# Will this change to a Trainium2 kernel pass its check?

The kernel runs 3 model parts in a row (unet, mamba780, pythia1b) on the 8 cores of one Trainium2 chip. It is written with Tile and Bass and kept as a source tree under src/, which a build step joins into one file. The check builds it, runs it in the instruction-level simulator with the race detector on, and compares the outputs with a reference. The source before the change passes.

## The change

~~~diff
--- a/src/common/kit.py
+++ b/src/common/kit.py
@@ -17,7 +17,7 @@
         self.pe, self.act, self.dve, self.pool = (tc.alloc_semaphore(f"{n}_at") for n in ("pe", "act", "dve", "pool"))
         self.par = [tc.alloc_semaphore(f"par{i}") for i in range(5)]
         self.ring = [tc.alloc_semaphore(f"ring{i}") for i in range(RING)]
-        self.sent, self.gone, self.settled = (tc.alloc_semaphore(n) for n in ("sent", "gone", "settled"))
+        self.sent, self.gone, self.rows, self.settled = (tc.alloc_semaphore(n) for n in ("sent", "gone", "rows", "settled"))
         self.recv = [tc.alloc_semaphore(f"recv{i}", fresh=True) for i in range(LANES)]
         self.credit = [tc.alloc_semaphore(f"credit{i}", fresh=True) for i in range(4)]
 def whole(tensor):
--- a/src/mamba/block.py
+++ b/src/mamba/block.py
@@ -14,10 +14,11 @@
     n = ssd.chunk(kit, n, 1, first)
     n = out.run(kit, n, 2, 7)
     n = ssd.values(kit, n, 1)
-    for b in (0, 1, 3):
-        n = handover.block(kit, n, b, (1, 2))
+    n = handover.block(kit, n, 0, (1, 2))
+    n = handover.block(kit, n, 1, (1, 2))
+    n = handover.block(kit, n, 3, (1, 2))
     g.wait_ge(s.act, n.act)
     exchange.grant(kit, 3, [m["Z0"], m["Z1"]])
     exchange.grant(kit, 0, [m["GP"]])
-    return n
+    return out.run(kit, n, 0, 0)
 
--- a/src/pythia/attn.py
+++ b/src/pythia/attn.py
@@ -9,7 +9,7 @@
         pe.wait_ge(s.ring[load % 8], 16 * (load // 8 + 1))
     pe.wait_ge(s.par[4], 16 * PARAM_LOADS)
     for t in range(16):
-        pe.wait_ge(s.dve, ready - 15 + t)
+        pe.wait_ge(s.dve, ready)
         g = slice(32 * (t % 4), 32 * (t % 4) + 32)
         for ps, a, b in halves:
             pe.matmul(ps[g], m["hA"][:, t], m["pqkv"][:, t, a:b], start=t < 4, stop=t >= 12 and t % 4 != 0)
@@ -72,7 +72,7 @@
 def softmax(kit, n):
     nc, m, s = kit.nc, kit.m, kit.s
     v, sx, p = nc.vector, m["sx"], m["pr"][:, 0:129]
-    v.wait_ge(s.dve, n.dve - 1)
+    v.wait_ge(s.dve, n.dve)
     v.tensor_reduce(sx[:, 0:1], m["sall"][:, 0:129], AX.X, ALU.max, negate=True).then_inc(s.dve)
     v.wait_ge(s.dve, n.dve + 1)
     v.tensor_scalar_mul(sx[:, 1:2], sx[:, 0:1], 0.0625).then_inc(s.dve)
--- a/src/pythia/block.py
+++ b/src/pythia/block.py
@@ -1,30 +1,29 @@
 from src.mamba import out, ssd
 from src.pythia import attn, ffn, final, norm
 def project(kit, n):
-    ready, decayed = n.dve + 24, []
+    ready, decayed = n.dve + 12, []
     def decays(kit, n):
         decayed.append(ssd.decays(kit, n, 2))
         return decayed[0]
     n = norm.run(kit, n, decays)
     n = ssd.links(kit, n, 2, decayed[0].act)
     n = attn.project(kit, n, ready)
-    return ffn.up(kit, n, ready + 16), n
+    return ffn.up(kit, n, ready + 4), n
 def attend(kit, n, qkv, values):
     up = n
     n = ssd.quadratic(kit, n, 2, values, qkv.dve)
     inside = n.pe
     n = attn.combine(kit, n, qkv.act, qkv.dve)
     combined = n.dve
+    n = ffn.hidden(kit, n, up.act, up.dve)
+    hid = n.act - 1
     n = ssd.gated(kit, n, 2, inside)
     gated = n.dve
     n = attn.scores(kit, n, combined)
     scored = n.pe
+    n = attn.turn(kit, n, scored)
+    n = attn.softmax(kit, n)
     n = ssd.turned(kit, n, 2, gated)
-    n = attn.turn(kit, n, scored)
-    n = ffn.hidden(kit, n, up.act, up.dve)
-    hid = n.act - 1
-    n = attn.softmax(kit, n)
-    n = out.run(kit, n, 0, 0)
     ffn.down(kit, hid)
     n = attn.weighted(kit, n)
     n = attn.values(kit, n, n.dve)
--- a/src/pythia/ffn.py
+++ b/src/pythia/ffn.py
@@ -7,7 +7,7 @@
     for load in range(UP, UP + 4):
         pe.wait_ge(s.ring[load % 8], 16 * (load // 8 + 1))
     for t in range(16):
-        pe.wait_ge(s.dve, ready - 15 + t)
+        pe.wait_ge(s.dve, ready)
         g = slice(32 * (t % 4), 32 * (t % 4) + 32)
         for i in range(2):
             mm = pe.matmul(kit.ps[(3, 7)[i]][g], m["hM"][:, t], m["pup"][:, t, 512 * i : 512 * i + 512], start=t < 4, stop=t >= 12)
--- a/src/pythia/final.py
+++ b/src/pythia/final.py
@@ -1,4 +1,5 @@
 from src.common import exchange
+from src.common import pe as pe_warm
 from src.common.kit import ALU
 from src.pythia.config import FIRST
 def send(kit, n):
@@ -13,6 +14,7 @@
     ps = kit.ps[5][:, 0:384].rearrange("p (c t) -> p c t", c=16)
     for lo, hi in ((0, 12), (12, 16)):
         pe.matmul(ps[:, lo:hi], m["identb"], m["xs"][:, lo % 12 : lo % 12 + hi - lo, FIRST:], start=lo == 0, stop=False)
+    pe_warm.warm(kit, 4, 10)
     pe.wait_ge(s.recv[0], 128)
     for r in range(8):
         mm = pe.matmul(kit.ps[5][:, 0:384], m["identb"], m["GP"][:, r], start=False, stop=r == 7)
--- a/src/pythia/norm.py
+++ b/src/pythia/norm.py
@@ -47,7 +47,6 @@
             pe.wait_ge(s.pool, n.pool + 1)
         else:
             pe.wait_ge(s.dve, n.dve + 5)
-        pe_warm.warm(kit, 5, 6)
         mm = pe.matmul(rows[:, i], st[:, col : col + 1].to_broadcast([32, 128]), m["identf"][R, R], start=True, stop=True)
     mm.then_inc(s.pe)
     v.wait_ge(s.act, n.act + 1)
@@ -56,10 +55,13 @@
     v.wait_ge(s.dve, n.dve + 7)
     v.tensor_tensor(m["xh"], m["xh"], rows[:, 1:2].to_broadcast([128, 12, 32]), ALU.mult).then_inc(s.dve)
     v.wait_ge(s.dve, n.dve + 8)
-    for name, gain, shift in (("hA", GA, BA), ("hM", GM, BM)):
-        for t in range(16):
-            g, b = (m["pp"][:, i + t : i + t + 1] for i in (gain, shift))
-            v.tensor_scalar(m[name][:, t], m["xh"][:, t % 12], g, b, ALU.mult, ALU.add).then_inc(s.dve)
-    pe_warm.warm(kit, 5, 8)
-    return then._replace(pe=then.pe + 1, dve=n.dve + 40, pool=n.pool + 1)
+    for k, (name, gain, shift) in enumerate((("hA", GA, BA), ("hM", GM, BM))):
+        for lo, hi in ((0, 12), (12, 16)):
+            x, width = m["xh"][:, lo % 12 : lo % 12 + hi - lo], hi - lo
+            g, b = (m["pp"][:, i + lo : i + hi].unsqueeze(2).to_broadcast([128, width, 32]) for i in (gain, shift))
+            v.tensor_tensor(m["xgain"][:, lo:hi], x, g, ALU.mult).then_inc(s.dve)
+            v.wait_ge(s.dve, n.dve + 9 + 4 * k + lo // 6)
+            v.tensor_tensor(m[name][:, lo:hi], m["xgain"][:, lo:hi], b, ALU.add).then_inc(s.dve)
+    pe_warm.warm(kit, 5, 4)
+    return then._replace(pe=then.pe + 1, dve=n.dve + 16, pool=n.pool + 1)
 
--- a/src/pythia/plan.py
+++ b/src/pythia/plan.py
@@ -20,6 +20,7 @@
     ("xs", 192704, (128, 12, 32), BF16, P_LN, P_END),
     ("hA", 68800, (128, 16, 32), BF16, P_LN, P_QKV),
     ("hM", 69824, (128, 16, 32), BF16, P_LN, P_FF),
+    ("xgain", 40960, (128, 16, 32), F32, P_LN, P_LN),
     ("lst", 211968, (128, 32), F32, P_LN, P_LN),
     ("qkvp", 199616, (128, 3, 256), BF16, P_QKV, P_QKV),
     ("rt", 59392, (128, 4, 2, 32), F32, P_QKV, P_QKV),
--- a/src/schedule.py
+++ b/src/schedule.py
@@ -37,8 +37,10 @@
     return cache.turn(kit, n, range(6), (2, 6))
 def settle(kit, n):
     g, s = kit.nc.gpsimd, kit.s
-    for lane, count in ((6, 64), (5, 64), (7, 16), (0, 128)):
+    for lane, count in ((5, 64), (6, 64), (7, 16)):
         g.wait_ge(s.recv[lane], count)
+        g.sem_inc(s.rows, 1)
+    g.wait_ge(s.recv[0], 128)
     g.wait_ge(s.sent, n.sent)
     g.wait_ge(s.gone, 16 * GRANTS)
     for i in range(8):
@@ -60,7 +62,7 @@
             stream.hold(kit, s.pe, n.pe - proj.PE_END + group)
             at = pythia_weights.rest(kit, name, at)
         n = block.scan(kit, n)
-        values = n.pool - 4
+        values = n.pool - 5
         rows = n
         n, qkv = pythia_block.project(kit, n)
         stream.hold(kit, s.pe, qkv.pe)
@@ -71,9 +73,11 @@
         done[s.pool, rows.pool] = [m["y0n"]]
         done[s.act, n.act] = done[s.dve, n.dve] = [m["orow"]]
         done[s.pool, n.pool] = []
-        done[s.settled, 1] = [ap for name, ap in m.items() if name not in ("y0n", "orow")] + kit.ps
+        for i, b in enumerate((2, 0, 1)):
+            done[s.rows, i + 1] = [m[f"Z{b}"]]
+        done[s.settled, 1] = [ap for name, ap in m.items() if name not in ("y0n", "orow", "Z0", "Z1", "Z2")] + kit.ps
     handover.store(kit)
-    for b in range(3):
+    for b in (2, 0, 1):
         out.store(kit, b)
     kit.nc.sync.dma_start(out=kit.outs[2], in_=m["orow"])
 
--- a/src/unet/attn.py
+++ b/src/unet/attn.py
@@ -2,85 +2,86 @@
 from src.common import exchange
 from src.common.kit import ACT, ALU, AX, N
 from src.unet.config import BK, BQ, BV, WK, WQ, WV
-PE_AT, ACT_AT, DVE_AT = (8, 12, 17, 22, 26), (8, 11, 15, 19, 21), (6, 12, 18, 24, 28)
 PE_END, ACT_END, DVE_END = 31, 24, 32
-S_AT = (4, 7, 11, 15, 20)
-O_AT = (12, 17, 22, 26, 30)
-M_AT = (15 + 1, 20 + 1, 25, 29, 31)
-MOUT_AT = (15, 19, 21, 23, 24)
-P_AT = (3, 4, 7, 8, 10, 11, 13, 14, 17, 18)
-MAX_AT = (2, 3, 4, 5, 8, 9, 14, 15, 20, 21)
-def scores(kit, n, b):
-    nc, m, s = kit.nc, kit.m, kit.s
-    for h in range(2):
-        rows = slice(64 * h, 64 * h + 64)
-        mm = nc.tensor.matmul(kit.ps[(2 + h, 6 + h)[b % 2]], m["q"][rows, 128 * b : 128 * b + 128], m["km"][rows, b // 4], start=True, stop=True)
-    mm.then_inc(s.pe)
+S_AT, T_AT = (4, 6, 8, 10, 13), (11, 15, 19, 23, 27)
+O_AT, M_AT = (14, 18, 22, 26, 30), (17, 21, 25, 29, 31)
+P_AT = (3, 4, 6, 7, 9, 10, 11, 12, 14, 15)
+TOUT_ACT, MOUT_AT = (13, 16, 18, 20, 22), (17, 19, 21, 23, 24)
+MAX_AT = (2, 3, 4, 5, 6, 7, 9, 10, 12, 13)
+TOUT_DVE, OOUT_AT = (11, 17, 21, 25, 29), (16, 20, 24, 28, 32)
+def banks(b):
+    return (6, 7) if b % 2 else (2, 3)
 def project_pe(kit, n):
     nc, m, s = kit.nc, kit.m, kit.s
     pe = nc.tensor
     def weights(first):
         for load in range(first, first + 3):
             pe.wait_ge(s.ring[load % 8], 16 * (load // 8 + 1))
-    def tiles(bank, w, lo, rhs, width):
+    def tiles(bank, w, lo, rhs, width, first=False):
         for t in range(10):
-            if bank == 0:
+            if first:
                 pe.wait_ge(s.dve, n.dve - 9 + t)
             mm = pe.matmul(kit.ps[bank][:, 0:width], m[w][:, t, lo : lo + 128], rhs(t), start=t == 0, stop=t == 9)
         mm.then_inc(s.pe)
-    def values(b):
-        for t in range(10):
-            ps = kit.ps[6 + b // 2][:, 256 * (b % 2) : 256 * (b % 2) + 256]
-            mm = pe.matmul(ps, m["hp"][:, t, 2 + 128 * b : 130 + 128 * b], m["wv"][:, t], start=t == 0, stop=t == 9)
-        return mm
+    def values(i):
+        for b in (2 * i, 2 * i + 1):
+            for t in range(10):
+                ps = kit.ps[4 + i][:, 256 * (b % 2) : 256 * (b % 2) + 256]
+                mm = pe.matmul(ps, m["hp"][:, t, 2 + 128 * b : 130 + 128 * b], m["wv"][:, t], start=t == 0, stop=t == 9)
+        mm.then_inc(s.pe)
     h = lambda t: m["hp"][:, t, 2:514]
     weights(WK)
     pe.wait_ge(s.act, n.act)
-    tiles(0, "wk", 0, h, 512)
+    tiles(0, "wk", 0, h, 512, True)
     weights(WQ)
     tiles(1, "wq", 0, h, 512)
     weights(WV)
     weights(WV + 3)
     values(0)
-    values(1).then_inc(s.pe)
     pe.wait_ge(s.act, n.act + 1)
     pe.wait_ge(s.dve, n.dve + 1)
     scores(kit, n, 0)
-    values(2)
-    values(3).then_inc(s.pe)
+    values(1)
+    scores(kit, n, 1)
     weights(WK + 3)
-    tiles(4, "wk", 128, h, 512)
-    pe.wait_ge(s.act, n.act + 5)
-    scores(kit, n, 1)
+    tiles(0, "wk", 128, h, 512)
+    pe.wait_ge(s.act, n.act + P_AT[1])
+    scores(kit, n, 2)
     weights(WQ + 3)
     pe.wait_ge(s.pool, n.pool + 2)
-    tiles(5, "wq", 128, lambda t: m["hx"][:, t], 128)
+    tiles(1, "wq", 128, lambda t: m["hx"][:, t], 128)
+    pe.wait_ge(s.act, n.act + P_AT[3])
+    scores(kit, n, 3)
+def scores(kit, n, b):
+    nc, m, s = kit.nc, kit.m, kit.s
+    for h in range(2):
+        rows = slice(64 * h, 64 * h + 64)
+        mm = nc.tensor.matmul(kit.ps[banks(b)[h]], m["q"][rows, 128 * b : 128 * b + 128], m["km"][rows, b // 4], start=True, stop=True)
+    mm.then_inc(s.pe)
 def attend_pe(kit, n):
     nc, m, s = kit.nc, kit.m, kit.s
     pe = nc.tensor
     def turn_mix(b):
-        pe.wait_ge(s.dve, n.dve + DVE_AT[b] + (6 if b < 3 else 4))
+        pe.wait_ge(s.dve, n.dve + OOUT_AT[b])
         pe.transpose(kit.psb(4 + b % 2)[:, 512:640], m["mixn"][:, b], m["identb"]).then_inc(s.pe)
     for b in range(5):
         for h in range(2):
             pe.wait_ge(s.act, n.act + P_AT[2 * b + h])
-            if b:
-                pe.wait_ge(*((s.dve, n.dve + DVE_AT[b - 1] + 1) if h else (s.act, n.act + ACT_AT[b - 1] + 1)))
+            if h:
+                pe.wait_ge(s.dve, n.dve + (TOUT_DVE[b - 1] if b else 8))
+            else:
+                pe.wait_ge(s.act, n.act + (TOUT_ACT[b - 1] if b else 8))
             for r in range(4):
                 part = slice(128 * r, 128 * r + 128)
-                mm = pe.transpose(kit.psb(h)[:, part], m["p"][:, (2 * b + h) % 4, part], m["identb"])
+                mm = pe.transpose(kit.psb(h)[:, part], m["p"][:, 2 * b + h, part], m["identb"])
             mm.then_inc(s.pe)
-        if b < 3:
-            pe.wait_ge(s.act, n.act + P_AT[2 * b + 1])
-            if b == 2:
-                pe.wait_ge(s.dve, n.dve + 6)
-            scores(kit, n, b + 2)
-        if b:
+        if b == 0:
+            pe.wait_ge(s.act, n.act + P_AT[5])
+            scores(kit, n, 4)
+        else:
             turn_mix(b - 1)
-        if b == 1:
-            pe.wait_ge(s.dve, n.dve + 6)
         for h in range(2):
-            pe.wait_ge(*((s.dve, n.dve + DVE_AT[b] + 1) if h else (s.act, n.act + ACT_AT[b] + 1)))
+            pe.wait_ge(*((s.dve, n.dve + TOUT_DVE[b]) if h else (s.act, n.act + TOUT_ACT[b])))
             lo = 128 * (b // 4) + 64 * h
             for r in range(4):
                 lhs = m["pT"][:, (2 * b + h) % 4, 128 * r : 128 * r + 128]
@@ -92,16 +93,15 @@
     a = nc.scalar
     def key(i, group):
         a.wait_ge(s.pe, n.pe + group)
-        a.activation(m["km"][:, i], kit.ps[4 * i], ACT.Identity, bias=m["po"][:, BK, i : i + 1]).then_inc(s.act)
+        a.activation(m["km"][:, i], kit.ps[0], ACT.Identity, bias=m["po"][:, BK, i : i + 1]).then_inc(s.act)
     def value(i, group):
         a.wait_ge(s.pe, n.pe + group)
-        a.copy(m["va"][:, 2 * i : 2 * i + 2].rearrange("p b c -> p (b c)"), kit.ps[6 + i]).then_inc(s.act)
+        a.copy(m["va"][:, 2 * i : 2 * i + 2].rearrange("p b c -> p (b c)"), kit.ps[4 + i]).then_inc(s.act)
     def exps(b):
-        for h in range(2):
-            u = 2 * b + h
+        sm = m["smax"]
+        for u in (2 * b, 2 * b + 1):
             a.wait_ge(s.dve, n.dve + MAX_AT[u])
-            sm = m["smax"]
-            a.activation(m["p"][:, u % 4], kit.ps[(2 + h, 6 + h)[b % 2]], ACT.Exp, bias=sm[:, u : u + 1], accum_out=sm[:, 10 + u : 11 + u]).then_inc(s.act)
+            a.activation(m["p"][:, u], kit.ps[banks(b)[u % 2]], ACT.Exp, bias=sm[:, u : u + 1], accum_out=sm[:, 10 + u : 11 + u]).then_inc(s.act)
     def mixed(b):
         a.wait_ge(s.pe, n.pe + M_AT[b])
         a.activation(m["hs"][:, 128 * b : 128 * b + 128], kit.psb(4 + b % 2)[:, 512:640], ACT.Identity, bias=m["po"][:, BV, b // 4 : b // 4 + 1]).then_inc(s.act)
@@ -109,15 +109,17 @@
     value(0, 3)
     exps(0)
     value(1, 5)
-    key(1, 6)
     exps(1)
+    key(1, 7)
+    exps(2)
+    exps(3)
     a.wait_ge(s.sent, n.sent)
     for b in range(5):
-        a.wait_ge(s.pe, n.pe + PE_AT[b] + 1)
+        a.wait_ge(s.pe, n.pe + T_AT[b])
         a.copy(m["pT"][:, 2 * b % 4], kit.psb(0)[:, 0:512]).then_inc(s.act)
-        if b < 3:
-            exps(b + 2)
-        if b:
+        if b == 0:
+            exps(4)
+        else:
             mixed(b - 1)
     mixed(4)
 def run_dve(kit, n):
@@ -126,25 +128,25 @@
     def query(i, group):
         v.wait_ge(s.pe, n.pe + group)
         width = (512, 128)[i]
-        v.tensor_scalar(m["q"][:, 512 * i : 512 * i + width], kit.ps[(1, 5)[i]][:, 0:width], m["po"][:, BQ, i : i + 1], 0.125, ALU.add, ALU.mult).then_inc(s.dve)
+        v.tensor_scalar(m["q"][:, 512 * i : 512 * i + width], kit.ps[1][:, 0:width], m["po"][:, BQ, i : i + 1], 0.125, ALU.add, ALU.mult).then_inc(s.dve)
     def maxima(b):
         v.wait_ge(s.pe, n.pe + S_AT[b])
         for h in range(2):
             u = 2 * b + h
-            v.tensor_reduce(sm[:, u : u + 1], kit.ps[(2 + h, 6 + h)[b % 2]], AX.X, ALU.max, negate=True).then_inc(s.dve)
+            v.tensor_reduce(sm[:, u : u + 1], kit.ps[banks(b)[h]], AX.X, ALU.max, negate=True).then_inc(s.dve)
     query(0, 2)
-    maxima(0)
-    maxima(1)
-    query(1, 8)
+    for b in range(3):
+        maxima(b)
+    query(1, 9)
+    maxima(3)
     for b in range(5):
-        at = n.dve + DVE_AT[b] + (3 if b < 3 else 1)
-        v.wait_ge(s.pe, n.pe + PE_AT[b] + 2)
+        v.wait_ge(s.pe, n.pe + T_AT[b] + 1)
         v.tensor_copy(m["pT"][:, (2 * b + 1) % 4], kit.psb(1)[:, 0:512]).then_inc(s.dve)
-        if b < 3:
-            maxima(b + 2)
+        if b == 0:
+            maxima(4)
         v.wait_ge(s.pe, n.pe + O_AT[b])
         v.reciprocal(sm[:, 20 + 2 * b : 22 + 2 * b], sm[:, 10 + 2 * b : 12 + 2 * b]).then_inc(s.dve)
-        v.wait_ge(s.dve, at + 1)
+        v.wait_ge(s.dve, n.dve + OOUT_AT[b] - 2)
         for h in range(2):
             cols = slice(64 * h, 64 * h + 64)
             v.tensor_scalar_mul(m["mixn"][:, b, cols], kit.ps[4 + b % 2][:, cols], sm[:, 20 + 2 * b + h : 21 + 2 * b + h]).then_inc(s.dve)
@@ -155,7 +157,7 @@
     exchange.grant(kit, 1, [m["Gm"]])
     for lo in (0, 5):
         g.tensor_copy(m["hx"][:, lo : lo + 5], m["hp"][:, lo : lo + 5, bass.ds(block * 128 + 2, 128)]).then_inc(s.pool)
-    g.wait_ge(s.pe, n.pe + 8)
+    g.wait_ge(s.pe, n.pe + 9)
     exchange.grant(kit, 2, [m["G0"]])
     g.wait_ge(s.credit[1], 16)
     for lane, (b, lo, hi) in enumerate(((1, 0, 256), (3, 256, 512), (4, 512, 640)), 2):
--- a/src/unet/plan.py
+++ b/src/unet/plan.py
@@ -4,7 +4,7 @@
 ROWS = [
     ("c1", 0, (128, 30, 160), BF16, U_IN, U_C1),
     ("c2", 9600, (128, 30, 160), BF16, U_IN, U_C2),
-    ("G", 19200, (128, 10, 512), BF16, U_IN, U_QKV),
+    ("G", 19200, (128, 10, 512), BF16, U_IN, U_C2),
     ("wq", 30720, (128, 10, 256), BF16, U_IN, U_QKV),
     ("wk", 35840, (128, 10, 256), BF16, U_IN, U_QKV),
     ("wv", 40960, (128, 10, 256), BF16, U_IN, U_QKV),
@@ -34,7 +34,7 @@
     ("q", 0, (128, 640), BF16, U_QKV, U_AT),
     ("km", 1280, (128, 2, 512), BF16, U_QKV, U_AT),
     ("va", 3328, (128, 4, 256), BF16, U_QKV, U_AT),
-    ("p", 5376, (128, 4, 512), BF16, U_AT, U_AT),
+    ("p", 15360, (128, 10, 512), BF16, U_AT, U_AT),
     ("pT", 9472, (128, 4, 512), BF16, U_AT, U_AT),
     ("mixn", 13568, (128, 5, 128), BF16, U_AT, U_O),
     ("smax", 14848, (128, 40), F32, U_AT, U_AT),
~~~

## Review

The diff's hunk in src/pythia/block.py reorders attend and moves out.run(kit, n, 0, 0) into src/mamba/block.py. In which order do project and attend issue their calls before the change, and which counters do they hand on to ssd, ffn and attn?

~~~text
$ cat -n src/pythia/block.py | sed -n '1,60p'
1	from src.mamba import out, ssd
2	from src.pythia import attn, ffn, final, norm
3	def project(kit, n):
4	    ready, decayed = n.dve + 24, []
5	    def decays(kit, n):
6	        decayed.append(ssd.decays(kit, n, 2))
7	        return decayed[0]
8	    n = norm.run(kit, n, decays)
9	    n = ssd.links(kit, n, 2, decayed[0].act)
10	    n = attn.project(kit, n, ready)
11	    return ffn.up(kit, n, ready + 16), n
12	def attend(kit, n, qkv, values):
13	    up = n
14	    n = ssd.quadratic(kit, n, 2, values, qkv.dve)
15	    inside = n.pe
16	    n = attn.combine(kit, n, qkv.act, qkv.dve)
17	    combined = n.dve
18	    n = ssd.gated(kit, n, 2, inside)
19	    gated = n.dve
20	    n = attn.scores(kit, n, combined)
21	    scored = n.pe
22	    n = ssd.turned(kit, n, 2, gated)
23	    n = attn.turn(kit, n, scored)
24	    n = ffn.hidden(kit, n, up.act, up.dve)
25	    hid = n.act - 1
26	    n = attn.softmax(kit, n)
27	    n = out.run(kit, n, 0, 0)
28	    ffn.down(kit, hid)
29	    n = attn.weighted(kit, n)
30	    n = attn.values(kit, n, n.dve)
31	    n = ffn.attended(kit, n, n.dve)
32	    n = final.send(kit, n)
33	    n = out.run(kit, n, 1, 0)
34	    return final.finish(kit, n)
~~~

The order is quadratic, combine, gated, scores, turned, turn, hidden, softmax, out.run(0, 0), with gated handed to ssd.turned and up.act, up.dve to ffn.hidden. The diff moves turned behind softmax and hidden before gated. Which banks, tiles and waits do ssd.quadratic, gated and turned use, and what does ssd do for the values count of block.scan?

~~~text
$ cat -n src/mamba/ssd.py | sed -n '1,80p'
1	from src.common import exchange
2	from src.common.arena import F32
3	from src.common.kit import ACT, ALU
4	from src.mamba import proj
5	from src.mamba.config import ORDER
6	LANE = {2: 3, 0: 4, 1: 2}
7	INSIDE, BEFORE, DECAY, TURNED = (0, 5, 0), (3, None, 2), (None, (1, 2), (1, 2)), (4, 4, 3)
8	def wide(col):
9	    return col.unsqueeze(2).to_broadcast([128, 6, 64])
10	def heads(ap):
11	    return ap.rearrange("p (h e) -> p h e", h=6)
12	def states(kit, n):
13	    nc, m, s = kit.nc, kit.m, kit.s
14	    v = nc.vector
15	    nc.tensor.wait_ge(s.act, n.act)
16	    nc.tensor.wait_ge(s.dve, n.dve)
17	    for b in range(2):
18	        mm = nc.tensor.matmul(kit.ps[6 + b][:, 0:384], m["pn"][:, b], m["vde"][:, b], start=True, stop=True)
19	    mm.then_inc(s.pe)
20	    v.wait_ge(s.pe, n.pe + 1)
21	    v.tensor_tensor(heads(m["t1"]), heads(kit.ps[6][:, 0:384]), wide(m["ec"][:, 1]), ALU.mult).then_inc(s.dve)
22	    v.wait_ge(s.dve, n.dve + 1)
23	    v.tensor_tensor(m["H"][:, 1], m["t1"], kit.ps[7][:, 0:384], ALU.add).then_inc(s.dve)
24	    nc.scalar.wait_ge(s.dve, n.dve + 1)
25	    nc.scalar.copy(m["H"][:, 0], kit.ps[6][:, 0:384]).then_inc(s.act)
26	    return n._replace(pe=n.pe + 1, act=n.act + 1, dve=n.dve + 2)
27	def values(kit, n, b):
28	    g, m, s = kit.nc.gpsimd, kit.m, kit.s
29	    g.tensor_tensor(heads(m["vdt"][:, b]), heads(m["vT"][:, b]), wide(m["dt"][:, b]), ALU.mult).then_inc(s.pool)
30	    proj.skip(kit, b, slice(0, 384), 0, 6)
31	    return n._replace(pool=n.pool + 2)
32	def decays(kit, n, i):
33	    s, b = kit.s, ORDER[i]
34	    kit.nc.tensor.wait_ge(s.act, n.act)
35	    kit.nc.tensor.wait_ge(s.dve, n.dve)
36	    proj.decays(kit, DECAY[i], b)
37	    kit.nc.scalar.wait_ge(s.dve, n.dve)
38	    proj.fades(kit, n, b, (1, 2), DECAY[i])
39	    return n._replace(pe=n.pe + 2, act=n.act + 6)
40	def links(kit, n, i, act):
41	    proj.links(kit, ORDER[i], i % 2, act - 6)
42	    return n._replace(dve=n.dve + 6)
43	def quadratic(kit, n, i, values_at, links_at):
44	    nc, m, s = kit.nc, kit.m, kit.s
45	    pe, b = nc.tensor, ORDER[i]
46	    inside = kit.ps[INSIDE[i]][:, 0:384]
47	    pe.wait_ge(s.pool, values_at)
48	    pe.wait_ge(s.dve, links_at)
49	    pe.matmul(inside, m["identb"], m["vs"][:, b], start=True, stop=False)
50	    for h in range(6):
51	        part = slice(64 * h, 64 * h + 64)
52	        mm = pe.matmul(inside[:, part], m["lk"][:, i % 2, h], m["vdt"][:, b, part], start=False, stop=h == 5)
53	    mm.then_inc(s.pe)
54	    if b:
55	        pe.matmul(kit.ps[BEFORE[i]][:, 0:384], m["uS"][:, 4, 128 * b : 128 * b + 128], m["H"][:, b - 1], start=True, stop=True).then_inc(s.pe)
56	    return n._replace(pe=n.pe + (2 if b else 1))
57	def gated(kit, n, i, group):
58	    v, m, s = kit.nc.vector, kit.m, kit.s
59	    b = ORDER[i]
60	    inside = kit.ps[INSIDE[i]][:, 0:384]
61	    v.wait_ge(s.pe, group)
62	    if b:
63	        v.tensor_tensor(heads(m["t1"]), heads(kit.ps[BEFORE[i]][:, 0:384]), wide(m["elr"][:, b]), ALU.mult).then_inc(s.dve)
64	        v.wait_ge(s.dve, n.dve + 1)
65	        v.tensor_tensor(m["t1"], m["t1"], inside, ALU.add).then_inc(s.dve)
66	        v.wait_ge(s.dve, n.dve + 2)
67	        v.tensor_tensor(m["yb"], m["t1"], m["sz"][:, b], ALU.mult).then_inc(s.dve)
68	    else:
69	        v.tensor_tensor(m["yb"], inside, m["sz"][:, b], ALU.mult).then_inc(s.dve)
70	    return n._replace(dve=n.dve + (3 if b else 1))
71	def turned(kit, n, i, gated_at):
72	    nc, m, s = kit.nc, kit.m, kit.s
73	    pe, v, g, b = nc.tensor, nc.vector, nc.gpsimd, ORDER[i]
74	    ys = m["ys"][:, i]
75	    nc.scalar.wait_ge(s.dve, gated_at)
76	    nc.scalar.activation(m["t1"], m["yb"], ACT.Square, accum_out=ys[:, 384:386].bitcast(F32)).then_inc(s.act)
77	    pe.wait_ge(s.dve, gated_at)
78	    ps = kit.psb(TURNED[i])
79	    for k in range(3):
80	        mm = pe.transpose(ps[:, 128 * k : 128 * k + 128], m["yb"][:, k::3], m["identb"])
~~~

The lines show quadratic using INSIDE[2]=0 and BEFORE[2]=2, turned writing psb(TURNED[2]=3), and values incrementing s.pool twice per call. The diff's ffn.up also writes bank 3. How does turned end, and what does it send and increment?

~~~text
$ cat -n src/mamba/ssd.py | sed -n '71,130p'
71	def turned(kit, n, i, gated_at):
72	    nc, m, s = kit.nc, kit.m, kit.s
73	    pe, v, g, b = nc.tensor, nc.vector, nc.gpsimd, ORDER[i]
74	    ys = m["ys"][:, i]
75	    nc.scalar.wait_ge(s.dve, gated_at)
76	    nc.scalar.activation(m["t1"], m["yb"], ACT.Square, accum_out=ys[:, 384:386].bitcast(F32)).then_inc(s.act)
77	    pe.wait_ge(s.dve, gated_at)
78	    ps = kit.psb(TURNED[i])
79	    for k in range(3):
80	        mm = pe.transpose(ps[:, 128 * k : 128 * k + 128], m["yb"][:, k::3], m["identb"])
81	    mm.then_inc(s.pe)
82	    v.wait_ge(s.pe, n.pe + 1)
83	    for k in range(3):
84	        part = slice(128 * k, 128 * k + 128)
85	        v.tensor_scalar_mul(ys[:, part], ps[:, part], m["gob"][:, k : k + 1]).then_inc(s.dve)
86	    g.wait_ge(s.credit[1], 32)
87	    g.wait_ge(s.act, n.act + 1)
88	    g.wait_ge(s.dve, n.dve + 3)
89	    exchange.send(kit, LANE[b], m[f"Y{b}"].bitcast(F32), ys[:, 0:386].bitcast(F32))
90	    return n._replace(pe=n.pe + 1, act=n.act + 1, dve=n.dve + 3, sent=n.sent + 16)
91	def chunk(kit, n, i, values_at):
92	    if i:
93	        n = decays(kit, n, i)
94	        n = links(kit, n, i, n.act)
95	    n = quadratic(kit, n, i, values_at, n.dve)
96	    n = gated(kit, n, i, n.pe)
97	    return turned(kit, n, i, n.dve)
~~~

Line 7 and lines 43 to 70 of src/mamba/ssd.py gave the banks of the third unit in quadratic, gated and turned as 0, 2 and 3. The diff's hunk in src/pythia/ffn.py writes banks 3 and 7 in up, and hidden is now issued before gated. Which counts do hidden and down wait on and return, and which banks do they read and write?

~~~text
$ cat -n src/pythia/ffn.py | sed -n '1,60p'
1	from src.common.kit import ACT, ALU
2	from src.pythia.config import BU, DOWN, FIRST, OUT, UP
3	BANKS = (1, 2, 3, 7)
4	def up(kit, n, ready):
5	    nc, m, s = kit.nc, kit.m, kit.s
6	    pe = nc.tensor
7	    for load in range(UP, UP + 4):
8	        pe.wait_ge(s.ring[load % 8], 16 * (load // 8 + 1))
9	    for t in range(16):
10	        pe.wait_ge(s.dve, ready - 15 + t)
11	        g = slice(32 * (t % 4), 32 * (t % 4) + 32)
12	        for i in range(2):
13	            mm = pe.matmul(kit.ps[(3, 7)[i]][g], m["hM"][:, t], m["pup"][:, t, 512 * i : 512 * i + 512], start=t < 4, stop=t >= 12)
14	    mm.then_inc(s.pe)
15	    nc.vector.wait_ge(s.pe, n.pe + 1)
16	    nc.vector.tensor_copy(m["upS"][:, 0:512], kit.ps[3]).then_inc(s.dve)
17	    nc.scalar.wait_ge(s.pe, n.pe + 1)
18	    nc.scalar.copy(m["upS"][:, 512:1024], kit.ps[7]).then_inc(s.act)
19	    return n._replace(pe=n.pe + 1, act=n.act + 1, dve=n.dve + 1)
20	def hidden(kit, n, act, dve):
21	    nc, m, s = kit.nc, kit.m, kit.s
22	    ps = kit.ps[1][:, 0:256]
23	    nc.tensor.wait_ge(s.act, act)
24	    nc.tensor.wait_ge(s.dve, dve)
25	    for k in range(8):
26	        mm = nc.tensor.matmul(ps[:, 32 * k : 32 * k + 32], m["upS"][:, 128 * k : 128 * k + 128], m["sel4b"], start=True, stop=True)
27	    mm.then_inc(s.pe)
28	    bias = m["pp"][:, BU : BU + 8].unsqueeze(2).to_broadcast([128, 8, 32])
29	    nc.vector.wait_ge(s.pe, n.pe + 1)
30	    nc.vector.tensor_tensor(m["pre"], ps.rearrange("p (k t) -> p k t", k=8), bias, ALU.add).then_inc(s.dve)
31	    nc.scalar.wait_ge(s.dve, n.dve + 1)
32	    nc.scalar.activation(m["hid"], m["pre"], ACT.Gelu_apprx_tanh).then_inc(s.act)
33	    nc.scalar.activation(m["sx"][:, 4:5], m["mhalf"][0:32], ACT.Exp).then_inc(s.act)
34	    return n._replace(pe=n.pe + 1, act=n.act + 2, dve=n.dve + 1)
35	def product(kit, i, lhs, rhs, last):
36	    g = slice(32 * (i % 4), 32 * (i % 4) + 32)
37	    for k, bank in enumerate(BANKS):
38	        mm = kit.nc.tensor.matmul(kit.ps[bank][g], lhs, rhs[:, 512 * k : 512 * k + 512], start=i < 4, stop=last)
39	    return mm
40	def down(kit, act):
41	    pe, m, s = kit.nc.tensor, kit.m, kit.s
42	    for load in range(DOWN, DOWN + 4):
43	        pe.wait_ge(s.ring[load % 8], 16 * (load // 8 + 1))
44	    pe.wait_ge(s.act, act)
45	    rows = [m[name][:, k] for name, count in (("pdA", 2), ("pdB", 1), ("pdC", 2), ("pdD", 3)) for k in range(count)]
46	    for k in range(8):
47	        product(kit, k, m["hid"][:, k], rows[k], k in (6, 7))
48	def attended(kit, n, dve):
49	    nc, m, s = kit.nc, kit.m, kit.s
50	    pe = nc.tensor
51	    pe.wait_ge(s.ring[OUT % 8], 16 * (OUT // 8 + 1))
52	    pe.wait_ge(s.dve, dve)
53	    for e in range(2):
54	        mm = product(kit, 8 + e, m["mixT"][:, e], m["pwo"][:, e], True)
55	    mm.then_inc(s.pe)
56	    for k, bank in enumerate(BANKS):
57	        out = m["dsb"][:, 512 * k : 512 * k + 512]
58	        engine = (nc.vector, nc.scalar)[k % 2]
59	        engine.wait_ge(s.pe, n.pe + 1)
60	        (nc.scalar.copy(out, kit.ps[bank]).then_inc(s.act) if k % 2 else nc.vector.tensor_copy(out, kit.ps[bank]).then_inc(s.dve))
~~~

ffn.down waits for ring loads and the hid count at lines 42 to 44 and then writes banks 1, 2, 3 and 7, whereas turned reads psb(3) on the vector engine at lines 83 to 85 of ssd.py. The diff takes out.run(0, 0) away from between them. What did out.run wait for on the tensor engine?

~~~text
$ cat -n src/mamba/out.py | sed -n '1,50p'
1	from src.common import exchange
2	from src.common.kit import ALU, AX
3	from src.common.arena import F32
4	from src.mamba.config import COLS, EPS, WO
5	from src.mamba.ssd import LANE
6	GATHERED = {2: 32, 0: 32, 1: 144}
7	ZLANE = {2: 5, 0: 6, 1: 7}
8	def run(kit, n, b, bank):
9	    nc, m, s = kit.nc, kit.m, kit.s
10	    v, pe, g = nc.vector, nc.tensor, nc.gpsimd
11	    Y, r, ps = m[f"Y{b}"], m["mrs"][:, b], kit.ps[bank][:, 0:COLS]
12	    v.wait_ge(s.recv[LANE[b]], GATHERED[b])
13	    sums = Y[:, :, 384:386].bitcast(F32).rearrange("p r one -> p (r one)")
14	    v.tensor_reduce(r[:, 0:1], sums, AX.X, ALU.add).then_inc(s.dve)
15	    v.wait_ge(s.dve, n.dve + 1)
16	    v.tensor_scalar(r[:, 0:1], r[:, 0:1], 1.0 / 3072.0, EPS, ALU.mult, ALU.add).then_inc(s.dve)
17	    g.wait_ge(s.dve, n.dve + 2)
18	    g.tensor_tensor(r[:, 1:2], r[:, 0:1], m["mhalf"], ALU.pow).then_inc(s.pool)
19	    pe.wait_ge(s.recv[LANE[b]], GATHERED[b])
20	    pe.wait_ge(s.ring[WO % 8], 16 * (WO // 8 + 1))
21	    pe.wait_ge(s.dve, n.dve)
22	    pe.wait_ge(s.act, n.act)
23	    for k in range(24):
24	        lhs = Y[:, k // 3, 128 * (k % 3) : 128 * (k % 3) + 128]
25	        mm = pe.matmul(ps, lhs, m["mwo"][:, k], start=k == 0, stop=k == 23)
26	    mm.then_inc(s.pe)
27	    v.wait_ge(s.pool, n.pool + 1)
28	    v.wait_ge(s.pe, n.pe + 1)
29	    v.scalar_tensor_tensor(m["yo"][:, b], ps, r[:, 1:2], m["xres"][:, b], ALU.mult, ALU.add).then_inc(s.dve)
30	    g.wait_ge(*((s.credit[2], 32) if b == 2 else (s.credit[3], 16)))
31	    g.wait_ge(s.dve, n.dve + 3)
32	    exchange.send(kit, ZLANE[b], m[f"Z{b}"], m["yo"][:, b])
33	    return n._replace(pe=n.pe + 1, dve=n.dve + 3, pool=n.pool + 1, sent=n.sent + 16)
34	def store(kit, b):
35	    kit.nc.sync.dma_start(out=kit.outs[1][128 * b : 128 * b + 128], in_=kit.m[f"Z{b}"].rearrange("p r c -> p (r c)"))
~~~

down waits on hid, a count that the diff now takes before turned, so it covers none of turned's reads of bank 3. The attend list of the diff puts scores, turn and softmax between hidden and turned. Which banks, waits and counts do these use, and does any tensor wait in them follow the three vector reads of turned?

~~~text
$ cat -n src/pythia/attn.py | sed -n '1,80p'
1	from src.common.kit import ACT, ALU, AX
2	from src.pythia.config import FIRST, QKV, V
3	from src.pythia.weights import PARAM_LOADS
4	def project(kit, n, ready):
5	    nc, m, s = kit.nc, kit.m, kit.s
6	    v, pe = nc.vector, nc.tensor
7	    halves = ((kit.ps[5], 0, 512), (kit.ps[6][:, 0:256], 512, 768))
8	    for load in range(QKV, QKV + 3):
9	        pe.wait_ge(s.ring[load % 8], 16 * (load // 8 + 1))
10	    pe.wait_ge(s.par[4], 16 * PARAM_LOADS)
11	    for t in range(16):
12	        pe.wait_ge(s.dve, ready - 15 + t)
13	        g = slice(32 * (t % 4), 32 * (t % 4) + 32)
14	        for ps, a, b in halves:
15	            pe.matmul(ps[g], m["hA"][:, t], m["pqkv"][:, t, a:b], start=t < 4, stop=t >= 12 and t % 4 != 0)
16	    for ps, a, b in halves:
17	        mm = pe.matmul(ps[0:32], m["ones"][0:1, 0:32], m["brow"][:, a:b], start=False, stop=True)
18	    mm.then_inc(s.pe)
19	    qk = kit.ps[5].rearrange("p (i e) -> p i e", i=2)
20	    lo, hi = qk[:, :, 0:32], qk[:, :, 32:64]
21	    cos, sin = (m["cs"][:, i : i + 1].to_broadcast([128, 2, 32]) for i in range(2))
22	    v.wait_ge(s.pe, n.pe + 1)
23	    for i, (a, b) in enumerate(((lo, cos), (hi, sin), (hi, cos), (lo, sin))):
24	        v.tensor_tensor(m["rt"][:, i], a, b, ALU.mult).then_inc(s.dve)
25	    v.tensor_copy(m["qkvp"][:, 0:2, 64:256], qk[:, :, 64:256]).then_inc(s.dve)
26	    v.wait_ge(s.dve, n.dve + 4)
27	    v.tensor_tensor(m["qkvp"][:, 0:2, 0:32], m["rt"][:, 0], m["rt"][:, 1], ALU.subtract).then_inc(s.dve)
28	    v.tensor_tensor(m["qkvp"][:, 0:2, 32:64], m["rt"][:, 2], m["rt"][:, 3], ALU.add).then_inc(s.dve)
29	    nc.scalar.wait_ge(s.pe, n.pe + 1)
30	    nc.scalar.copy(m["qkvp"][:, 2], kit.ps[6][:, 0:256]).then_inc(s.act)
31	    return n._replace(pe=n.pe + 1, act=n.act + 1, dve=n.dve + 7)
32	def combine(kit, n, act, dve):
33	    nc, m, s = kit.nc, kit.m, kit.s
34	    v = nc.vector
35	    flat, ps = m["qkvp"].rearrange("p k e -> p (k e)"), kit.ps[4][:, 0:192]
36	    nc.tensor.wait_ge(s.act, act)
37	    nc.tensor.wait_ge(s.dve, dve)
38	    for i in range(6):
39	        mm = nc.tensor.matmul(ps[:, 32 * i : 32 * i + 32], flat[:, 128 * i : 128 * i + 128], m["sel4b"], start=True, stop=True)
40	    mm.then_inc(s.pe)
41	    v.wait_ge(s.pe, n.pe + 1)
42	    v.tensor_copy(m["qT"], ps[:, 0:64].rearrange("p (e t) -> p e t", e=2)).then_inc(s.dve)
43	    v.tensor_copy(m["qkvT"].rearrange("p k t -> p (k t)"), ps).then_inc(s.dve)
44	    v.memset(m["s32"], 0.0).then_inc(s.dve)
45	    v.wait_ge(s.dve, n.dve + 2)
46	    v.tensor_tensor(m["prod"], m["qkvT"][:, 0:2], m["qkvT"][:, 2:4], ALU.mult).then_inc(s.dve)
47	    return n._replace(pe=n.pe + 1, dve=n.dve + 4)
48	def scores(kit, n, dve):
49	    nc, m, s = kit.nc, kit.m, kit.s
50	    pe, out = nc.tensor, kit.ps[5][:, 0:32]
51	    pe.wait_ge(s.dve, dve - 3)
52	    for b in range(24):
53	        t = FIRST + b
54	        for e in range(2):
55	            pe.matmul(out[:, t : t + 1], m["KT"][:, b, e], m["qT"][:, e, t : t + 1], start=e == 0, stop=e == 1)
56	    pe.wait_ge(s.dve, dve)
57	    for e in range(2):
58	        mm = pe.matmul(kit.ps[6][0:32, 256:257], m["prod"][:, e], m["onesf"][:, 0:1], start=e == 0, stop=e == 1)
59	    mm.then_inc(s.pe)
60	    return n._replace(pe=n.pe + 1)
61	def turn(kit, n, scored):
62	    nc, m, s = kit.nc, kit.m, kit.s
63	    v = nc.vector
64	    v.wait_ge(s.pe, scored)
65	    v.tensor_copy(m["s32"][:, FIRST:], kit.ps[5][:, FIRST:32]).then_inc(s.dve)
66	    nc.tensor.wait_ge(s.dve, n.dve + 1)
67	    nc.tensor.transpose(kit.ps[6][0:32, 0:128], m["s32"], m["identf"]).then_inc(s.pe)
68	    v.wait_ge(s.pe, n.pe + 1)
69	    v.tensor_copy(m["sall"][:, 0:128], kit.ps[6][0:32, 0:128]).then_inc(s.dve)
70	    v.tensor_copy(m["sall"][:, 128:129], kit.ps[6][0:32, 256:257]).then_inc(s.dve)
71	    return n._replace(pe=n.pe + 1, dve=n.dve + 3)
72	def softmax(kit, n):
73	    nc, m, s = kit.nc, kit.m, kit.s
74	    v, sx, p = nc.vector, m["sx"], m["pr"][:, 0:129]
75	    v.wait_ge(s.dve, n.dve - 1)
76	    v.tensor_reduce(sx[:, 0:1], m["sall"][:, 0:129], AX.X, ALU.max, negate=True).then_inc(s.dve)
77	    v.wait_ge(s.dve, n.dve + 1)
78	    v.tensor_scalar_mul(sx[:, 1:2], sx[:, 0:1], 0.0625).then_inc(s.dve)
79	    nc.scalar.wait_ge(s.dve, n.dve + 2)
80	    nc.scalar.activation(p, m["sall"][:, 0:129], ACT.Exp, bias=sx[:, 1:2], scale=0.0625, accum_out=sx[:, 2:3]).then_inc(s.act)
~~~

In scores, turn and softmax as printed, no: they precede turned in the diff's order, so their waits come too early; out.run waits for n.dve and n.act on the tensor engine (out.py lines 21 and 22). Open: down's ring waits, the new s.rows count, p over G, xgain at 40960. On what do the weight loads hold, and what do settle and done order in src/schedule.py?

~~~text
$ cat -n src/schedule.py | sed -n '28,88p'
28	def unet(kit, n):
29	    n = consts.build(kit, n)
30	    early_loads(kit)
31	    n = intake.run(kit, n)
32	    n = conv.first(kit, n, mamba_weights.params)
33	    n = conv.second(kit, n, pythia_weights.parameters)
34	    n = attn.run(kit, n)
35	    pe.warm(kit, 2, 16)
36	    n = output.run(kit, n)
37	    return cache.turn(kit, n, range(6), (2, 6))
38	def settle(kit, n):
39	    g, s = kit.nc.gpsimd, kit.s
40	    for lane, count in ((6, 64), (5, 64), (7, 16), (0, 128)):
41	        g.wait_ge(s.recv[lane], count)
42	    g.wait_ge(s.sent, n.sent)
43	    g.wait_ge(s.gone, 16 * GRANTS)
44	    for i in range(8):
45	        g.wait_ge(s.ring[i], 16 * ((END - 1 - i) // 8 + 1))
46	    g.sem_inc(s.settled, 1)
47	def run(kit):
48	    s, m, done = kit.s, kit.m, {}
49	    with kit.tc.tile_critical(name="all", done=done):
50	        n = unet(kit, N())
51	        turned = n.pe
52	        n = norm.setup(kit, n, 4)
53	        n = prenorm.setup(kit, n)
54	        pe.warm(kit, 1, 20)
55	        n = block.project(kit, n)
56	        stream.hold(kit, s.pe, turned)
57	        at = pythia_weights.rest(kit, "pwo", OUT)
58	        at = pythia_weights.rest(kit, "pdB", at)
59	        for name, group in (("pdA", 8), ("pdC", 17)):
60	            stream.hold(kit, s.pe, n.pe - proj.PE_END + group)
61	            at = pythia_weights.rest(kit, name, at)
62	        n = block.scan(kit, n)
63	        values = n.pool - 4
64	        rows = n
65	        n, qkv = pythia_block.project(kit, n)
66	        stream.hold(kit, s.pe, qkv.pe)
67	        pythia_weights.rest(kit, "pdD", at)
68	        n = pythia_block.attend(kit, n, qkv, values)
69	        settle(kit, n)
70	        done[s.act, rows.act] = [m["y0n"]]
71	        done[s.pool, rows.pool] = [m["y0n"]]
72	        done[s.act, n.act] = done[s.dve, n.dve] = [m["orow"]]
73	        done[s.pool, n.pool] = []
74	        done[s.settled, 1] = [ap for name, ap in m.items() if name not in ("y0n", "orow")] + kit.ps
75	    handover.store(kit)
76	    for b in range(3):
77	        out.store(kit, b)
78	    kit.nc.sync.dma_start(out=kit.outs[2], in_=m["orow"])
~~~

out.run's lines 21 and 22 were among the tensor waits that stood between turned and down, as was turn's wait on s.dve (attn.py line 66); after the diff the ring waits of down remain. Where is DOWN defined, where are its loads issued, and do the lines that issue them hold on any counter before the load?

~~~text
$ grep -rnE 'DOWN|pdA|pdB|pdC|pdD|def hold|def rest|hold\(' src
src/pythia/config.py:20:K, V, QKV, UP, OUT, DOWN, END = 57, 58, 59, 62, 66, 67, 71
src/pythia/plan.py:11:    ("pdB", 94336, (128, 1, 2048), BF16, M_SSD, P_FF),
src/pythia/plan.py:12:    ("pdA", 51200, (128, 2, 2048), BF16, M_SSD, P_FF),
src/pythia/plan.py:13:    ("pdC", 60608, (128, 2, 2048), BF16, M_SSD, P_FF),
src/pythia/plan.py:14:    ("pdD", 110720, (128, 3, 2048), BF16, P_AT, P_FF),
src/pythia/weights.py:12:def rest(kit, name, at):
src/pythia/weights.py:15:    src = {"pwo": stream.rows(ins["pythia1b_w_o"]), "pdA": down[:, 0:2], "pdB": down[:, 2:3], "pdC": down[:, 3:5], "pdD": down[:, 5:8]}
src/pythia/ffn.py:2:from src.pythia.config import BU, DOWN, FIRST, OUT, UP
src/pythia/ffn.py:42:    for load in range(DOWN, DOWN + 4):
src/pythia/ffn.py:45:    rows = [m[name][:, k] for name, count in (("pdA", 2), ("pdB", 1), ("pdC", 2), ("pdD", 3)) for k in range(count)]
src/schedule.py:18:    stream.hold(kit, recv[2], 64)
src/schedule.py:20:    stream.hold(kit, recv[2], 112)
src/schedule.py:23:    stream.hold(kit, recv[4], 16)
src/schedule.py:25:    stream.hold(kit, recv[5], 48)
src/schedule.py:56:        stream.hold(kit, s.pe, turned)
src/schedule.py:58:        at = pythia_weights.rest(kit, "pdB", at)
src/schedule.py:59:        for name, group in (("pdA", 8), ("pdC", 17)):
src/schedule.py:60:            stream.hold(kit, s.pe, n.pe - proj.PE_END + group)
src/schedule.py:66:        stream.hold(kit, s.pe, qkv.pe)
src/schedule.py:67:        pythia_weights.rest(kit, "pdD", at)
src/common/stream.py:2:def hold(kit, sem, value):
src/unet/conv.py:29:def rest(kit, w, ps, silu):
src/unet/weights.py:31:        stream.hold(kit, kit.s.recv[lane], 32)
~~~

The loads hold on s.pe values at schedule.py lines 56, 60 and 66, the last being qkv.pe, a count taken before attend begins. The settle lanes and done entries sit at lines 38 to 46 and 70 to 74. Left over from the diff: p moves to offset 15360 in src/unet/plan.py. Which unet tiles lie in bytes 15360 to 25600, and until which phase?

~~~text
$ cat -n src/unet/plan.py | sed -n '1,50p'
1	from src.common.arena import BF16, F32, U_AT, U_C1, U_C2, U_IN, U_O, U_QKV
2	D = 168064
3	E = D + 24576
4	ROWS = [
5	    ("c1", 0, (128, 30, 160), BF16, U_IN, U_C1),
6	    ("c2", 9600, (128, 30, 160), BF16, U_IN, U_C2),
7	    ("G", 19200, (128, 10, 512), BF16, U_IN, U_QKV),
8	    ("wq", 30720, (128, 10, 256), BF16, U_IN, U_QKV),
9	    ("wk", 35840, (128, 10, 256), BF16, U_IN, U_QKV),
10	    ("wv", 40960, (128, 10, 256), BF16, U_IN, U_QKV),
11	    ("wo", 46080, (128, 10, 160), BF16, U_IN, U_O),
12	    ("xo", 49280, (128, 4, 160), BF16, U_IN, U_C2),
13	    ("hp", D, (128, 10, 516), BF16, U_IN, U_QKV),
14	    ("Gm", D + 10336, (128, 8, 640), BF16, U_QKV, U_O),
15	    ("hs", 29440, (128, 640), BF16, U_IN, U_O),
16	    ("hr", D + 21824, (32, 512), BF16, U_IN, U_O),
17	    ("hx", D + 22848, (128, 10, 128), BF16, U_QKV, U_QKV),
18	    ("x2", E + 864, (128, 512), F32, U_C2, U_O),
19	    ("x2r", E + 2912, (32, 512), F32, U_C2, U_O),
20	    ("rp", E + 4960, (128, 512), F32, U_C1, U_O),
21	    ("urow", E + 7008, (6, 160), BF16, U_IN, U_IN),
22	    ("crow1", E + 7328, (2, 160), BF16, U_IN, U_C1),
23	    ("crow2", E + 7648, (1, 160), BF16, U_IN, U_C2),
24	    ("urow_o", E + 7968, (1, 160), BF16, U_IN, U_O),
25	    ("hrow", E + 8288, (30, 128), BF16, U_IN, U_IN),
26	    ("pc", E + 8544, (128, 6, 2), F32, U_IN, U_C2),
27	    ("ph", E + 8608, (128, 30), F32, U_IN, U_IN),
28	    ("po", E + 8736, (128, 3, 2), F32, U_IN, U_AT),
29	    ("bn", E + 8768, (128, 2, 12), F32, U_IN, U_C2),
30	    ("mv", E + 8864, (128, 2, 3), F32, U_IN, U_C2),
31	    ("gs", E + 8896, (4, 4), F32, U_IN, U_C2),
32	    ("aff", E + 8928, (128, 3, 2, 2), F32, U_IN, U_C2),
33	    ("AF", E + 8992, (128, 3, 10, 2), F32, U_IN, U_QKV),
34	    ("q", 0, (128, 640), BF16, U_QKV, U_AT),
35	    ("km", 1280, (128, 2, 512), BF16, U_QKV, U_AT),
36	    ("va", 3328, (128, 4, 256), BF16, U_QKV, U_AT),
37	    ("p", 5376, (128, 4, 512), BF16, U_AT, U_AT),
38	    ("pT", 9472, (128, 4, 512), BF16, U_AT, U_AT),
39	    ("mixn", 13568, (128, 5, 128), BF16, U_AT, U_O),
40	    ("smax", 14848, (128, 40), F32, U_AT, U_AT),
41	]
~~~

schedule.py showed no hold on s.dve in lines 28 to 78. Still open are the bytes 40960 to 43008 of xgain in src/pythia/plan.py and the tile G, now ending at U_C2. Which plan rows have offsets from 20000 to 49999 in an M_ or P_ phase, and where is G read?

~~~text
$ grep -rnE '^    \("[A-Za-z0-9]+", (2[0-9]|3[0-9]|4[0-9])[0-9]{3}, .*(M_|P_)|m\["G"\]' src
src/mamba/plan.py:11:    ("G0", 30720, (128, 10, 512), BF16, U_O, M_SSD),
src/mamba/plan.py:20:    ("sqb", 40960, (128, 10, 384), BF16, M_PRE, M_PRE),
src/mamba/plan.py:48:    ("lk", 47136, (128, 2, 6, 128), BF16, M_PROJ, P_AT),
src/mamba/plan.py:54:    ("Y2", 40960, (128, 8, 386), BF16, M_PROJ, M_OUT),
src/mamba/plan.py:59:    ("Z2", 27648, (128, 8, 192), BF16, M_OUT, P_END),
src/mamba/plan.py:60:    ("Z0", 30720, (128, 8, 192), BF16, M_OUT, P_END),
src/pythia/plan.py:29:    ("qkvT", 39936, (128, 6, 32), F32, P_QKV, P_AT),
src/pythia/plan.py:30:    ("pTb", 40704, (128, 32), BF16, P_AT, P_AT),
src/pythia/plan.py:31:    ("mixT", 40768, (128, 2, 32), BF16, P_AT, P_FF),
src/pythia/plan.py:32:    ("sx", 40896, (32, 8), F32, P_AT, P_AT),
src/pythia/plan.py:43:    ("GP", 33792, (128, 8, 384), BF16, P_LN, P_END),
src/unet/intake.py:74:    exchange.grant(kit, 0, [m["G"]])
src/unet/conv.py:98:    exchange.grant(kit, 0, [kit.m["G"]])
src/unet/share.py:23:    send_main(kit, rnd, i, kit.m["G"][:, :, lo:hi], kit.m["hs"][:, lo:hi])
src/unet/share.py:26:    send_rem(kit, rnd, i, kit.m["G"][:, :, lo:hi], kit.m["hr"][:, lo:hi])
src/unet/share.py:34:            v.tensor_scalar(m["hp"][:, t, 2 + lo : 2 + hi], m["G"][:, t, lo:hi], af[:, t, 0:1], af[:, t, 1:2], ALU.mult, ALU.add).then_inc(s.dve)
~~~

The grep pointed to src/common/stream.py line 2 for hold and to src/pythia/weights.py line 12 for rest. The ring waits of down could close the bank 3 hazard if a hold reached past turned. Which queue executes hold, and which semaphore does a load increment?

~~~text
$ cat -n src/common/stream.py | sed -n '1,30p'
1	from src.common.kit import RING
2	def hold(kit, sem, value):
3	    kit.nc.sync.wait_ge(sem, value)
4	def issue(kit, first, loads, engine=None):
5	    q, ring = engine or kit.nc.sync, kit.s.ring
6	    loads = list(loads)
7	    for i, (dst, src) in enumerate(loads, first):
8	        if i >= RING:
9	            q.wait_ge(ring[i % RING], 16 * (i // RING))
10	        q.dma_start(out=dst, in_=src).then_inc(ring[i % RING], 16)
11	    return first + len(loads)
12	def rows(tensor):
13	    return tensor.rearrange("(t p) c -> p t c", p=128)
~~~

hold is a wait on the sync queue, and issue signals only the ring; rest receives no counter and runs before attend, so bank 3 gains no wait. G is read at share.py line 34. Among the printed rows xgain overlaps Y2, sqb and the unet row wv. In src/pythia/final.py the diff adds a warm on bank 4: what is around it, and does a wait precede it?

~~~text
$ cat -n src/pythia/final.py | sed -n '1,40p'
1	from src.common import exchange
2	from src.common.kit import ALU
3	from src.pythia.config import FIRST
4	def send(kit, n):
5	    g, m, s = kit.nc.gpsimd, kit.m, kit.s
6	    g.wait_ge(s.credit[0], 48)
7	    g.wait_ge(s.dve, n.dve)
8	    exchange.send(kit, 0, m["GP"], m["part"].rearrange("p c t -> p (c t)"))
9	    return n._replace(sent=n.sent + 16)
10	def finish(kit, n):
11	    nc, m, s = kit.nc, kit.m, kit.s
12	    v, pe = nc.vector, nc.tensor
13	    ps = kit.ps[5][:, 0:384].rearrange("p (c t) -> p c t", c=16)
14	    for lo, hi in ((0, 12), (12, 16)):
15	        pe.matmul(ps[:, lo:hi], m["identb"], m["xs"][:, lo % 12 : lo % 12 + hi - lo, FIRST:], start=lo == 0, stop=False)
16	    pe.wait_ge(s.recv[0], 128)
17	    for r in range(8):
18	        mm = pe.matmul(kit.ps[5][:, 0:384], m["identb"], m["GP"][:, r], start=False, stop=r == 7)
19	    mm.then_inc(s.pe)
20	    v.wait_ge(s.pe, n.pe + 1)
21	    v.tensor_tensor(m["fin"], ps, m["bsum"].unsqueeze(2).to_broadcast([128, 16, 24]), ALU.add).then_inc(s.dve)
22	    pe.wait_ge(s.dve, n.dve + 1)
23	    for half in range(2):
24	        for k in range(8):
25	            mm = pe.transpose(kit.psb((6, 0)[half])[0:24, 128 * k : 128 * k + 128], m["fin"][:, 8 * half + k], m["identb"])
26	        mm.then_inc(s.pe)
27	    v.wait_ge(s.pe, n.pe + 2)
28	    v.tensor_copy(m["orow"][:, 0:1024], kit.psb(6)[0:24]).then_inc(s.dve)
29	    nc.scalar.wait_ge(s.pe, n.pe + 3)
30	    nc.scalar.copy(m["orow"][:, 1024:2048], kit.psb(0)[0:24]).then_inc(s.act)
31	    return n._replace(pe=n.pe + 3, act=n.act + 1, dve=n.dve + 2)
~~~

final.py places the warm before the wait on recv[0]. attend calls out.run(1, 0) before finish, and out.py lines 21 and 22 wait on the tensor engine for n.dve and n.act, so earlier reads of bank 4 are ordered. p, xgain and bank 3 were worked through; the conv side of c2 was not opened. Does the run show the bank 3 hazard?

## Verdict

1. The change issues hidden before gated, moves turned behind softmax, and takes out.run(0, 0) from between turned and down. 2. Main risk, bank 3: turned transposes into psb(3) (ssd.py 7, 78-80) and the vector engine reads it (83-85). down then writes BANKS 1, 2, 3, 7 (ffn.py 3, 35-47). 3. Before, out.run waited on the tensor engine for n.dve (out.py 21), and the hid count followed turned's vector work, since hidden stood behind turned. 4. Now hid (ffn.py 31-32) precedes turned. down's other waits are ring loads; their holds end at qkv.pe (schedule.py 66), before attend. No printed wait orders the three reads before the write: it likely fires as a data race. 5. Bank 2: gated's reads end before turned's tensor wait (ssd.py 77); closed. 6. p over G: share.py 34 reads G on the vector engine, and the maxima that the exponentials await follow there; closed for G. p over c2: conv's reads were not opened; open, likely safe. 7. xgain over Y2: out.run(2) waits on the vector engine for its products (out.py 28) before the norm; closed for that row. 8. Bank 4 warm: out.run(1, 0) waits first (out.py 21-22); closed. 9. Settle: rows rises on one engine in lane order 5, 6, 7, matching stores 2, 0, 1 (ZLANE, out.py 7); closed.

Forecast: data race.

## The check

~~~text
tile_stack_unet_mamba780_pythia1b.py: 36 modules, 1863 lines
E   concourse.bass_interp.WorkerRaceCondition: Worker process crashed during simulation: 1 (exit code 1), 2 (exit code 1), 3 (exit code 1), 4 (exit code 1), 5 (exit code 1), 6 (exit code 1), 7 (exit code 1), 8 (exit code 1)
E   Worker 1 raised bass_rust.PsumBankConflict: PSUM bank conflict (core 0): DVE READ(bank3) and the earlier PE WRITE(bank3) both use PSUM bank 3, partitions 0-31, and nothing orders them: the earlier instruction is PE instruction #1085 and engine DVE is only synchronized with PE instructions through #1066. Two engines may not access one 2048-byte PSUM bank within the same 32-partition quadrant at the same time, reads included and whether or not their bytes overlap (here partitions 0-31 on PE and 0-127 on DVE): the bank is one single-ported RAM per partition and the hardware does not arbitrate. On trn2 the NEFF runs to completion and NRT reports TRAINIUM_NC_ERROR_TYPE_PSUM_COLLISION (NRT_EXEC_COMPLETED_WITH_ERR, code 1004), a colliding read can return corrupted data and a colliding Activation or DVE write is mostly dropped; measured for every pairing of a PE write, an Activation read or write and a DVE read or write in one block, clean across quadrants and across banks. Order the two with a semaphore wait, or put them on different banks. (neuron-cc's scheduler fences such pairs, in a
E   Prior Instruction I-2662 :  PE Matmult out=[dt.float32@bank3_set:[[512, 32], [1, 512]]] in=[dt.bfloat16@timed_kernel/pdC_205_set+3072:[[4096, 128], [1, 512]], dt.bfloat16@timed_kernel/hid_231_set+128:[[256, 128], [1, 32]]] start_tensor_calc=False stop_tensor_calc=False tile_size=(128, 32) tile_position=(0, 0)  layer=timed_kernel
E   Current Instruction I-2632 : DVE TensorScalarPtr wait:S[pe_at]>=114 out=[dt.bfloat16@timed_kernel/ys_188_set+800:[[1200, 128], [1, 128]]] in=[dt.bfloat16@bank3_set:[[1024, 128], [1, 128]], dt.bfloat16@timed_kernel/gob_158_set:[[3, 128], [1, 1]]] op0=AluOpType.mult reverse0=False op1=AluOpType.bypass reverse1=False apply_transpose=False is_tensor_scalar_addr=False is_scalar_tensor_tensor=False is_tensor_tensor_scan=False negate_second_output=False  update:S[dve_at]++1 layer=timed_kernel
E   Prior WRITE AP: PhysicalAccessPattern(ap=[[512, 32], [1, 512]], offset=0, dtype=dt.float32, dynamic_ap_info=None, memref='bank3', memsetref='bank3_set', shape_register=None, bass_ap=None)
E   Current READ AP: PhysicalAccessPattern(ap=[[1024, 128], [1, 128]], offset=0, dtype=dt.bfloat16, dynamic_ap_info=None, memref='bank3', memsetref='bank3_set', shape_register=None, bass_ap=None)
E   Prior Instruction Traceback:
E     File "test_sim_stack_unet_mamba780_pythia1b.py", line 1161, in test_tile_stack_unet_mamba780_pythia1b
E       _rtest()
E     File "test_sim_stack_unet_mamba780_pythia1b.py", line 867, in test_tile_stack_unet_mamba780_pythia1b
E       _ret = tile_stack_unet_mamba780_pythia1b_kernel(tc, ins, outs)
E     File "src/main.py:10, in tile_stack_unet_mamba780_pythia1b_kernel
E       schedule__run(kit)
E     File "src/schedule.py:70, in schedule__run
E       n = pythia_block__attend(kit, n, qkv, values)
E     File "src/pythia/block.py:27, in pythia_block__attend
E       pythia_ffn__down(kit, hid)
E     File "src/pythia/ffn.py:47, in pythia_ffn__down
E       pythia_ffn__product(kit, k, m["hid"][:, k], rows[k], k in (6, 7))
E     File "src/pythia/ffn.py:38, in pythia_ffn__product
E       mm = kit.nc.tensor.matmul(kit.ps[bank][g], lhs, rhs[:, 512 * k : 512 * k + 512], start=i < 4, stop=last)
E   Current Instruction Traceback:
E     File "test_sim_stack_unet_mamba780_pythia1b.py", line 1161, in test_tile_stack_unet_mamba780_pythia1b
E       _rtest()
E     File "test_sim_stack_unet_mamba780_pythia1b.py", line 867, in test_tile_stack_unet_mamba780_pythia1b
E       _ret = tile_stack_unet_mamba780_pythia1b_kernel(tc, ins, outs)
E     File "src/main.py:10, in tile_stack_unet_mamba780_pythia1b_kernel
E       schedule__run(kit)
E     File "src/schedule.py:70, in schedule__run
E       n = pythia_block__attend(kit, n, qkv, values)
E     File "src/pythia/block.py:26, in pythia_block__attend
E       n = mamba_ssd__turned(kit, n, 2, gated)
E     File "src/mamba/ssd.py:85, in mamba_ssd__turned
E       v.tensor_scalar_mul(ys[:, part], ps[:, part], m["gob"][:, k : k + 1]).then_inc(s.dve)
E   (The other workers' errors are in this exception's `raised`, and on stderr.)
1 failed
~~~

## Finding the cause

The run shows the bank 3 hazard: ffn.py line 47 writes bank 3 and ssd.py line 85 reads it on the vector engine unordered. Two cures offer themselves: a wait in down, or another bank for turned, named at ssd.py line 7. Which banks do the later attn functions weighted and values use?

~~~text
$ cat -n src/pythia/attn.py | sed -n '72,130p'
72	def softmax(kit, n):
73	    nc, m, s = kit.nc, kit.m, kit.s
74	    v, sx, p = nc.vector, m["sx"], m["pr"][:, 0:129]
75	    v.wait_ge(s.dve, n.dve)
76	    v.tensor_reduce(sx[:, 0:1], m["sall"][:, 0:129], AX.X, ALU.max, negate=True).then_inc(s.dve)
77	    v.wait_ge(s.dve, n.dve + 1)
78	    v.tensor_scalar_mul(sx[:, 1:2], sx[:, 0:1], 0.0625).then_inc(s.dve)
79	    nc.scalar.wait_ge(s.dve, n.dve + 2)
80	    nc.scalar.activation(p, m["sall"][:, 0:129], ACT.Exp, bias=sx[:, 1:2], scale=0.0625, accum_out=sx[:, 2:3]).then_inc(s.act)
81	    v.wait_ge(s.act, n.act + 1)
82	    v.reciprocal(sx[:, 3:4], sx[:, 2:3]).then_inc(s.dve)
83	    v.wait_ge(s.dve, n.dve + 3)
84	    v.tensor_scalar_mul(p, p, sx[:, 3:4]).then_inc(s.dve)
85	    return n._replace(act=n.act + 1, dve=n.dve + 4)
86	def weighted(kit, n):
87	    nc, m, s = kit.nc, kit.m, kit.s
88	    v, pe = nc.vector, nc.tensor
89	    pt, new = kit.ps[6][:, 288:320], kit.ps[6][:, 320:352]
90	    pe.wait_ge(s.dve, n.dve)
91	    pe.transpose(pt, m["pr"][:, 0:128], m["identf"][0:32, 0:32])
92	    pe.matmul(new, m["pr"][:, 128:129].to_broadcast([32, 128]), m["identf"][0:32, 0:32], start=True, stop=True).then_inc(s.pe)
93	    v.wait_ge(s.pe, n.pe + 1)
94	    v.tensor_copy(m["pTb"], pt).then_inc(s.dve)
95	    v.tensor_tensor(m["prod"], m["qkvT"][:, 4:6], new.unsqueeze(1).to_broadcast([128, 2, 32]), ALU.mult).then_inc(s.dve)
96	    v.memset(m["mixT"], 0.0).then_inc(s.dve)
97	    return n._replace(pe=n.pe + 1, dve=n.dve + 3)
98	def values(kit, n, dve):
99	    nc, m, s = kit.nc, kit.m, kit.s
100	    mix = kit.ps[5][:, 64:128]
101	    nc.tensor.wait_ge(s.ring[V % 8], 16 * (V // 8 + 1))
102	    nc.tensor.wait_ge(s.dve, dve - 2)
103	    for b in range(24):
104	        for e in range(2):
105	            at = 32 * e + FIRST + b
106	            mm = nc.tensor.matmul(mix[:, at : at + 1], m["pV"][:, b, 128 * e : 128 * e + 128], m["pTb"][:, FIRST + b : FIRST + b + 1], start=True, stop=True)
107	    mm.then_inc(s.pe)
108	    nc.vector.wait_ge(s.pe, n.pe + 1)
109	    nc.vector.wait_ge(s.dve, dve)
110	    mix = mix.rearrange("p (e k) -> p e k", e=2)
111	    nc.vector.tensor_tensor(m["mixT"][:, :, FIRST:], mix[:, :, FIRST:], m["prod"][:, :, FIRST:], ALU.add).then_inc(s.dve)
112	    return n._replace(pe=n.pe + 1, dve=n.dve + 1)
~~~

ssd.py line 7 gives the third unit INSIDE bank 0, whose reads end before turned's tensor wait at line 77. Bank 0 would free turned from down's banks 1, 2, 3 and 7. Which lines of src/pythia name bank 0, or pass it to a warm?

~~~text
$ grep -rnE 'psb?\[0\]|psb\(|warm\(|ps\[|TURNED|kit\.ps\b' src/pythia
src/pythia/norm.py:12:    params.turn(kit, m["prows"][0:104], kit.psb(bank)[:, 0:104]).then_inc(s.pe)
src/pythia/norm.py:14:    nc.vector.tensor_copy(m["pp"][:, 0:104], kit.psb(bank)[:, 0:104]).then_inc(s.dve)
src/pythia/norm.py:24:    raw = kit.psb(3)[:, 0:384]
src/pythia/norm.py:44:    rows = kit.ps[4][:, 0:64].rearrange("p (i k) -> p i k", i=2)
src/pythia/norm.py:65:    pe_warm.warm(kit, 5, 4)
src/pythia/final.py:14:    ps = kit.ps[5][:, 0:384].rearrange("p (c t) -> p c t", c=16)
src/pythia/final.py:16:        pe.matmul(ps[:, lo:hi], m["identb"], m["xs"][:, lo % 12 : lo % 12 + hi - lo, FIRST:], start=lo == 0, stop=False)
src/pythia/final.py:17:    pe_warm.warm(kit, 4, 10)
src/pythia/final.py:20:        mm = pe.matmul(kit.ps[5][:, 0:384], m["identb"], m["GP"][:, r], start=False, stop=r == 7)
src/pythia/final.py:27:            mm = pe.transpose(kit.psb((6, 0)[half])[0:24, 128 * k : 128 * k + 128], m["fin"][:, 8 * half + k], m["identb"])
src/pythia/final.py:30:    v.tensor_copy(m["orow"][:, 0:1024], kit.psb(6)[0:24]).then_inc(s.dve)
src/pythia/final.py:32:    nc.scalar.copy(m["orow"][:, 1024:2048], kit.psb(0)[0:24]).then_inc(s.act)
src/pythia/attn.py:7:    halves = ((kit.ps[5], 0, 512), (kit.ps[6][:, 0:256], 512, 768))
src/pythia/attn.py:15:            pe.matmul(ps[g], m["hA"][:, t], m["pqkv"][:, t, a:b], start=t < 4, stop=t >= 12 and t % 4 != 0)
src/pythia/attn.py:17:        mm = pe.matmul(ps[0:32], m["ones"][0:1, 0:32], m["brow"][:, a:b], start=False, stop=True)
src/pythia/attn.py:19:    qk = kit.ps[5].rearrange("p (i e) -> p i e", i=2)
src/pythia/attn.py:30:    nc.scalar.copy(m["qkvp"][:, 2], kit.ps[6][:, 0:256]).then_inc(s.act)
src/pythia/attn.py:35:    flat, ps = m["qkvp"].rearrange("p k e -> p (k e)"), kit.ps[4][:, 0:192]
src/pythia/attn.py:39:        mm = nc.tensor.matmul(ps[:, 32 * i : 32 * i + 32], flat[:, 128 * i : 128 * i + 128], m["sel4b"], start=True, stop=True)
src/pythia/attn.py:42:    v.tensor_copy(m["qT"], ps[:, 0:64].rearrange("p (e t) -> p e t", e=2)).then_inc(s.dve)
src/pythia/attn.py:50:    pe, out = nc.tensor, kit.ps[5][:, 0:32]
src/pythia/attn.py:58:        mm = pe.matmul(kit.ps[6][0:32, 256:257], m["prod"][:, e], m["onesf"][:, 0:1], start=e == 0, stop=e == 1)
src/pythia/attn.py:65:    v.tensor_copy(m["s32"][:, FIRST:], kit.ps[5][:, FIRST:32]).then_inc(s.dve)
src/pythia/attn.py:67:    nc.tensor.transpose(kit.ps[6][0:32, 0:128], m["s32"], m["identf"]).then_inc(s.pe)
src/pythia/attn.py:69:    v.tensor_copy(m["sall"][:, 0:128], kit.ps[6][0:32, 0:128]).then_inc(s.dve)
src/pythia/attn.py:70:    v.tensor_copy(m["sall"][:, 128:129], kit.ps[6][0:32, 256:257]).then_inc(s.dve)
src/pythia/attn.py:89:    pt, new = kit.ps[6][:, 288:320], kit.ps[6][:, 320:352]
src/pythia/attn.py:100:    mix = kit.ps[5][:, 64:128]
src/pythia/ffn.py:13:            mm = pe.matmul(kit.ps[(3, 7)[i]][g], m["hM"][:, t], m["pup"][:, t, 512 * i : 512 * i + 512], start=t < 4, stop=t >= 12)
src/pythia/ffn.py:16:    nc.vector.tensor_copy(m["upS"][:, 0:512], kit.ps[3]).then_inc(s.dve)
src/pythia/ffn.py:18:    nc.scalar.copy(m["upS"][:, 512:1024], kit.ps[7]).then_inc(s.act)
src/pythia/ffn.py:22:    ps = kit.ps[1][:, 0:256]
src/pythia/ffn.py:26:        mm = nc.tensor.matmul(ps[:, 32 * k : 32 * k + 32], m["upS"][:, 128 * k : 128 * k + 128], m["sel4b"], start=True, stop=True)
src/pythia/ffn.py:38:        mm = kit.nc.tensor.matmul(kit.ps[bank][g], lhs, rhs[:, 512 * k : 512 * k + 512], start=i < 4, stop=last)
src/pythia/ffn.py:60:        (nc.scalar.copy(out, kit.ps[bank]).then_inc(s.act) if k % 2 else nc.vector.tensor_copy(out, kit.ps[bank]).then_inc(s.dve))
src/pythia/ffn.py:64:        mm = pe.matmul(kit.ps[4][:, 32 * c : 32 * c + 32], m["dsb"][:, 128 * c : 128 * c + 128], m["sel4b"], start=True, stop=True)
src/pythia/ffn.py:67:    nc.vector.tensor_copy(m["part"], kit.ps[4].rearrange("p (c t) -> p c t", c=16)[:, :, FIRST:]).then_inc(s.dve)
src/pythia/cache.py:9:        ps = kit.psb(banks[i % 2])
src/pythia/cache.py:14:            mm = nc.tensor.transpose(ps[:, 128 * k : 128 * k + 128], m["pK"][:, b, 128 * e : 128 * e + 128], m["identb"])
~~~

attn.py lines 86 to 112 use banks 5 and 6 in weighted and values, and the grep of src/pythia shows bank 0 at final.py line 27, behind out.run(1, 0). gated's reads of bank 0 end before the wait at ssd.py line 77. Does the check pass with turned's third unit on bank 0?

The message names the vector read of bank 3 at ssd.py line 85 and the earlier matrix write of bank 3 at ffn.py line 47. The change in src/pythia/block.py issues turned just before ffn.down. TURNED[2] is 3 (ssd.py line 7), and down writes BANKS 1, 2, 3 and 7. Down waits for ring loads and the count hid, but hid is now taken before turned, so it covers none of turned's three vector reads. Formerly hidden stood after turned, and out.run(0, 0) waited on n.dve before down. Bank 0 is free there: gated's read of it ends before the wait at ssd.py line 77, and the next writer, out.run(1, 0), waits for n.dve at out.py line 21.

~~~diff
--- a/src/mamba/ssd.py
+++ b/src/mamba/ssd.py
@@ -4,7 +4,7 @@
 from src.mamba import proj
 from src.mamba.config import ORDER
 LANE = {2: 3, 0: 4, 1: 2}
-INSIDE, BEFORE, DECAY, TURNED = (0, 5, 0), (3, None, 2), (None, (1, 2), (1, 2)), (4, 4, 3)
+INSIDE, BEFORE, DECAY, TURNED = (0, 5, 0), (3, None, 2), (None, (1, 2), (1, 2)), (4, 4, 0)
 def wide(col):
     return col.unsqueeze(2).to_broadcast([128, 6, 64])
 def heads(ap):
~~~

The bank 3 conflict between turned and down should disappear, because turned then uses bank 0, whose earlier and later accesses are ordered. The check likely passes; a remaining fault would likely lie in a part that the run had not yet reached, such as the tail of attend or the stores.

~~~text
tile_stack_unet_mamba780_pythia1b.py: 36 modules, 1863 lines
Relative error of output 0 in the simulator: 3.719e-03
Relative error of output 1 in the simulator: 5.310e-03
Relative error of output 2 in the simulator: 6.142e-03
1 passed
~~~

## Why

In src/pythia/block.py the change issues attn.turn, ffn.hidden and attn.softmax before ssd.turned and moves out.run(0, 0) away, so ffn.down directly follows turned. Both use PSUM bank 3: the vector engine reads it at src/mamba/ssd.py line 85, and down's matmuls write it at src/pythia/ffn.py line 38. Down's own waits, ring loads and hid, cover none of these reads. The first run reported PsumBankConflict between these accesses; setting TURNED[2] to 0 alone made the check pass. The runs do not isolate which lost order would have sufficed: turn's tensor wait on s.dve, hid's place or out.run's tensor wait.

With turned and down sharing bank 3, the check passed where tensor waits covering turned's vector reads stood between them and failed where none did; with turned on bank 0, the new order passed.

Read before the verdict: src/pythia/block.py:1-60, src/mamba/ssd.py:1-80, src/mamba/ssd.py:71-130, src/pythia/ffn.py:1-60, src/mamba/out.py:1-50, src/pythia/attn.py:1-80, src/schedule.py:28-88, src/unet/plan.py:1-50, src/common/stream.py:1-30, src/pythia/final.py:1-40.
